# Will this change to a Trainium2 kernel pass its check?

The kernel runs 3 model parts in a row (bertl, mixerl, mpt1b) on the 8 cores of one Trainium2 chip. It is written with Tile and Bass and kept as a source tree under src/, which a build step joins into one file. The check builds it, runs it in the instruction-level simulator with the race detector on, and compares the outputs with a reference. The source before the change passes.

## The change

~~~diff
--- a/src/mpt1b/fold.py
+++ b/src/mpt1b/fold.py
@@ -2,13 +2,14 @@
 from src.common.weave import Done, Idle, Need, Step
 ALU = mybir.AluOpType
 def lane(k):
-    yield Need("mix1_sent")
+    yield Need("columns_b")
+    yield Need("max1")
     g, each = k["g_p"], 4
     for j in range(8):
         w, v = k[f"w_pup{j // each}"][:, j % each, :], k[f"w_pup{2 + j // each}"][:, j % each, :]
         yield Idle("v")
-        k.nc.scalar.mul(v, v, g[:, 8 + j : 9 + j])
+        k.nc.vector.tensor_scalar(out=v, in0=v, scalar1=g[:, 8 + j : 9 + j], scalar2=None, op0=ALU.mult)
         k.nc.vector.scalar_tensor_tensor(out=w, in0=w, scalar=g[:, j : j + 1], in1=v, op0=ALU.mult, op1=ALU.add)
-        yield Step(v=1.2, s=1.2, slack=1.2)
+        yield Step(v=1.6, slack=1.6)
     yield Done("w_pup")
 
~~~

## Review

The diff moves the lane in src/mpt1b/fold.py from waiting on mix1_sent to waiting on columns_b and max1, and moves a multiply from nc.scalar to nc.vector. Where are these three names, and w_pup and g_p, set, signalled and awaited in src/?

~~~text
$ grep -rnE 'mix1_sent|columns_b|max1|w_pup|g_p\b' src
src/mpt1b/mlp.py:11:    yield Need("w_pup")
src/mpt1b/mlp.py:13:    w_up, w_down = Parts(k, "w_pup", 2, K_STEPS), Parts(k, "w_pdown", 4, HIDDEN_TILES)
src/mpt1b/plan.py:4:    **{f"w_pup{n}": Buf((128, 4, 1024), "load", "end" if n < 2 else "chan") for n in range(4)},
src/mpt1b/fold.py:5:    yield Need("mix1_sent")
src/mpt1b/fold.py:6:    g, each = k["g_p"], 4
src/mpt1b/fold.py:8:        w, v = k[f"w_pup{j // each}"][:, j % each, :], k[f"w_pup{2 + j // each}"][:, j % each, :]
src/mpt1b/fold.py:13:    yield Done("w_pup")
src/mpt1b/loads.py:10:    k.stream.add(pieces(k, "w_pup", "mpt1b_w_up"))
src/bertl/loads.py:17:    vectors |= {"b_tu": w["mixerl_b_tu0"], "g_c": w["mixerl_g_c0"], "b_c": w["mixerl_b_c0"], "b_cup": w["mixerl_b_c0up"], "g_p": w["mpt1b_g_m"]}
src/bertl/loads.py:18:    k.keep("columns_b", Columns(k, "b", vectors, nc.gpsimd))
src/bertl/qkv.py:12:    yield Need(f"qk{seg}" if seg == 0 else "max1")
src/bertl/qkv.py:18:        k["columns_b"].flip()
src/bertl/qkv.py:19:        yield Done("columns_b")
src/bertl/oproj.py:35:    yield Need("columns_b")
src/bertl/oproj.py:36:    yield Need("mix1_sent")
src/schedule.py:18:    yield Need("columns_b")
~~~

The grep showed Done columns_b at src/bertl/qkv.py line 19 after a flip, Need max1 at line 12 of that file, Columns built with g_p in src/bertl/loads.py lines 17 and 18, and w_pup buffers in src/mpt1b/plan.py line 4. When does the flip run in src/bertl/qkv.py, and what does it stand behind?

~~~text
$ cat -n src/bertl/qkv.py | sed -n '1,60p'
1	from concourse import mybir
2	from src.bertl.config import HEAD, HEADS, K_STEPS, SCALE, SEG
3	from src.bertl.inputs import flip_tile
4	from src.common.mm import chain_steps
5	from src.common.tokens import SEG_TILES
6	from src.common.weave import Done, Hold, Need, Step
7	ALU, ACT = mybir.AluOpType, mybir.ActivationFunctionType
8	def lane(k):
9	    for seg in range(2):
10	        yield from queries_and_keys(k, seg)
11	def values_lane(k, seg):
12	    yield Need(f"qk{seg}" if seg == 0 else "max1")
13	    k.nc.gpsimd.memset(k.keep(f"vA{seg}", k.buf("vA", seg))[:, :, :, HEAD : HEAD + 1], 1.0)
14	    yield from values(k, seg, 0, 4)
15	    yield from values(k, seg, 4, 1)
16	    yield Done(f"v{seg}", 0.2)
17	    if seg == 1:
18	        k["columns_b"].flip()
19	        yield Done("columns_b")
20	def queries_and_keys(k, seg):
21	    tiles = SEG_TILES[seg]
22	    for n in ("qT", "kT", "qA", "kA"):
23	        k.keep(n + str(seg), k.buf(n, seg))
24	    for n in "qk":
25	        k.nc.gpsimd.memset(k[f"{n}A{seg}"][HEAD:, :, :], 0.0)
26	    k.nc.gpsimd.memset(k[f"kA{seg}"][HEAD : HEAD + 1, :, :], 1.0)
27	    for t in tiles[:4]:
28	        yield flip_tile(k, t)
29	        if seg == 0:
30	            k.warmer.emit(2)
31	    if seg == 0:
32	        k["columns_a"].flip()
33	        k.nc.vector.tensor_scalar(out=k.keep("b_q8", k.buf("b_q8")), in0=k["b_q"], scalar1=SCALE, scalar2=None, op0=ALU.mult)
34	    yield from project(k, "q", seg, 0, 512)
35	    yield from project(k, "k", seg, 0, 512)
36	    yield flip_tile(k, tiles[4])
37	    yield from project(k, "q", seg, 512, 128)
38	    yield from project(k, "k", seg, 512, 128)
39	    yield augment(k, seg)
40	    yield Done(f"qk{seg}", 0.2)
41	def project(k, which, seg, lo, n):
42	    yield Hold("misc", True)
43	    ps, at, w = k.banks.misc(), seg * SEG + lo, k[f"w_{which}"]
44	    yield from chain_steps(k, ps[:, :n], [(w[:, j, :], k["xT"][:, j, at : at + n]) for j in range(K_STEPS)], n, 2 if n > 256 else 8)
45	    bias, scale = (k["b_q8"], SCALE) if which == "q" else (k["b_k"], 1.0)
46	    k.nc.scalar.activation(out=k[f"{which}T{seg}"][:, lo : lo + n], in_=ps[:, :n], func=ACT.Identity, bias=bias, scale=scale)
47	    yield Step(s=0.3 + n / 1200, slack=2.0)
48	    yield Hold("misc", False)
49	def augment(k, seg):
50	    for n in ("q", "k"):
51	        src, dst = k[f"{n}T{seg}"], k[f"{n}A{seg}"]
52	        for h in range(HEADS):
53	            k.nc.gpsimd.tensor_copy(out=dst[:HEAD, h, :], in_=src[h * HEAD : (h + 1) * HEAD, :])
54	    return Step()
55	def values(k, seg, lo, n):
56	    yield Hold("misc", True)
57	    vA, ps = k[f"vA{seg}"], k.banks.misc((128, 4, 128))
58	    for t in range(n):
59	        at = seg * SEG + (lo + t) * 128
60	        yield from chain_steps(k, ps[:, t, :], [(k["xT"][:, j, at : at + 128], k["w_v"][:, j, :]) for j in range(K_STEPS)], 128, 8)
~~~

The flip runs at line 18 of src/bertl/qkv.py, just after values of segment 1 and ahead of Done columns_b at line 19. Columns is named in src/bertl/loads.py line 18. What memory does flip in src/common/columns.py write for g_p, and on which engine?

~~~text
$ cat -n src/common/columns.py | sed -n '1,60p'
1	from concourse import mybir
2	from src.common.stream import Load, issue
3	class Columns:
4	    def __init__(self, k, group, vectors, engine):
5	        self.k, self.raw, self.cols, self.at = k, k.buf(f"rows_{group}"), k.buf(f"cols_{group}"), 0
6	        loads = []
7	        for name, v in vectors.items():
8	            n = v.shape[0] // 128
9	            k.keep(name, self.cols[:, self.at : self.at + n])
10	            loads.append(Load(self.raw[self.at : self.at + n, :], v.rearrange("(j p) -> j p", p=128)))
11	            self.at += n
12	        issue(k, loads, engine)
13	    def flip(self):
14	        k, n = self.k, self.at
15	        ps = k.banks.single((128, 1024), mybir.dt.bfloat16)
16	        k.nc.tensor.transpose(ps[:, :n], self.raw[:n, :], k.consts.eye[:n, :n])
17	        k.nc.vector.tensor_copy(out=self.cols[:, :n], in_=ps[:, :n])
~~~

Lines 5 to 17 of src/common/columns.py showed g_p as a slice of cols_b written by nc.vector at line 17; how long cols_b is kept they did not show. Where are cols_b, max1 and the stream set in src/?

~~~text
$ grep -rnE 'cols_|rows_|Done\(|stream|w_pup|\"max|fold' src
src/mpt1b/norm.py:16:    yield Done("n3_sent")
src/mpt1b/norm.py:17:    yield Done("n3", 2.3, 2.8)
src/mpt1b/mlp.py:11:    yield Need("w_pup")
src/mpt1b/mlp.py:13:    w_up, w_down = Parts(k, "w_pup", 2, K_STEPS), Parts(k, "w_pdown", 4, HIDDEN_TILES)
src/mpt1b/mlp.py:29:        yield Done(f"p{c}", 2.6, 1.5)
src/mpt1b/plan.py:4:    **{f"w_pup{n}": Buf((128, 4, 1024), "load", "end" if n < 2 else "chan") for n in range(4)},
src/mpt1b/fold.py:8:        w, v = k[f"w_pup{j // each}"][:, j % each, :], k[f"w_pup{2 + j // each}"][:, j % each, :]
src/mpt1b/fold.py:13:    yield Done("w_pup")
src/mpt1b/loads.py:1:from src.common.stream import Load
src/mpt1b/loads.py:10:    k.stream.add(pieces(k, "w_pup", "mpt1b_w_up"))
src/mpt1b/loads.py:12:    k.stream.put_off(pieces(k, "w_pdown", "mpt1b_w_down"))
src/bertl/norm_m.py:10:        k.stream.catch_up(6, k.last_stats)
src/bertl/norm_m.py:34:    yield Done("y0_rest")
src/bertl/inputs.py:2:from src.common.stream import Load, issue
src/bertl/plan.py:13:    "rows_a": Buf((16, 128), "load", "proj"),
src/bertl/plan.py:14:    "rows_b": Buf((96, 128), "load", "proj"),
src/bertl/plan.py:15:    "cols_a": Buf((128, 16), "load", "end", F32),
src/bertl/plan.py:16:    "cols_b": Buf((128, 96), "load", "end", F32),
src/bertl/ffn.py:18:    return Done(f"b_{which}{n}", 2.6 if which == "first" else 6.0, 1.45 * (z - a))
src/bertl/ffn.py:33:    yield Done("first_done")
src/bertl/ffn.py:46:    yield Done("b_rest_sent")
src/bertl/scores.py:21:    yield Done(f"max{seg}", 0.1)
src/bertl/loads.py:5:from src.common.stream import Load, by_partition, by_rows, issue
src/bertl/loads.py:26:def load_rows_late(k):
src/bertl/softmax.py:9:        yield Need(f"max{seg}")
src/bertl/softmax.py:19:        yield Done(f"mix{seg}_sent")
src/bertl/softmax.py:20:        yield Done(f"mix{seg}", 3.0, 1.7)
src/bertl/qkv.py:12:    yield Need(f"qk{seg}" if seg == 0 else "max1")
src/bertl/qkv.py:16:    yield Done(f"v{seg}", 0.2)
src/bertl/qkv.py:19:        yield Done("columns_b")
src/bertl/qkv.py:40:    yield Done(f"qk{seg}", 0.2)
src/bertl/oproj.py:47:    yield Done(f"x1_{n}", 2.6, 1.2 + width * 0.075)
src/bertl/oproj.py:52:        yield Done(f"x1c{n}", 1.5)
src/schedule.py:6:from src.mixerl import channel_ffn, channel_norm, fold, loads as mloads, token_mix, token_norm
src/schedule.py:7:from src.mpt1b import fold as pfold, loads as ploads, mlp, norm as pnorm
src/schedule.py:22:    yield fold.fold(k)
src/schedule.py:29:        yield Done("y0_out", 0, 2.9)
src/schedule.py:35:    yield Done("y0_rest_out", 0, 8.5)
src/schedule.py:38:    yield Done("y1_out", 0, 5.7)
src/schedule.py:47:        bloads.load_rows_late(k)
(74 lines in all)
~~~

The grep showed cols_b kept from load to end in src/bertl/plan.py line 16, max1 done at src/bertl/scores.py line 21, and the stream adding w_pup in src/mpt1b/loads.py line 10. Where in src/schedule.py is pfold.lane woven, beside which lanes, and when are the mpt1b loads begun?

~~~text
$ cat -n src/schedule.py | sed -n '1,75p'
1	from concourse import mybir
2	from src.bertl import ffn as bffn, loads as bloads, norm_m, oproj, qkv, scores, softmax
3	from src.common.outputs import gather_out
4	from src.common.warm import Warmer
5	from src.common.weave import Done, Idle, Need, Weaver
6	from src.mixerl import channel_ffn, channel_norm, fold, loads as mloads, token_mix, token_norm
7	from src.mpt1b import fold as pfold, loads as ploads, mlp, norm as pnorm
8	ENGINES = {mybir.EngineType.PE, mybir.EngineType.Activation, mybir.EngineType.DVE, mybir.EngineType.SP}
9	def spine(k):
10	    yield from norm_m.first(k)
11	    yield from token_norm.lane(k)
12	    yield from token_mix.lane(k)
13	    yield from channel_norm.lane(k)
14	def tail(k):
15	    yield from channel_ffn.finish(k, "crit")
16	    yield from pnorm.lane(k)
17	def side_work(k):
18	    yield Need("columns_b")
19	    yield Idle("v")
20	    yield mloads.prepare(k)
21	    yield Idle("v")
22	    yield fold.fold(k)
23	def outputs(k):
24	    y0, y1 = k.outs[0], k.outs[1]
25	    y0_first = (("hx_sent", 0, 1, 2), ("hx_sent", 1, 0, 2), ("delta_sent", 2, 512, 1))
26	    for event, n, row, step in y0_first:
27	        yield Need(event)
28	        gather_out(k, k.buf(f"y0_all_first{n}"), k["y0_first"][32 * n : 32 * n + 32, :], y0, ((2, row, step),))
29	        yield Done("y0_out", 0, 2.9)
30	    yield Need("n3_sent")
31	    yield Need("m_rest_sent")
32	    yield Need("y0_rest")
33	    gather_out(k, k.buf("y0_all_rest"), k["y0_rest"], y0, ((4, 768, 1),))
34	    gather_out(k, k.buf("y1_all_crit"), k["y1_crit"], y1, ((2, 1, 2),))
35	    yield Done("y0_rest_out", 0, 8.5)
36	    yield Need("y1_rest")
37	    gather_out(k, k.buf("y1_all_rest"), k["y1_rest"][32:, :], y1, ((2, 0, 2), (2, 512, 1)))
38	    yield Done("y1_out", 0, 5.7)
39	def run(k):
40	    with k.tc.manual_schedule(engines=ENGINES):
41	        bloads.load_early(k)
42	        k.warmer = Warmer(k)
43	        k.warmer.emit(9)
44	        bloads.load_late(k)
45	        mloads.load_up(k)
46	        ploads.load_up(k)
47	        bloads.load_rows_late(k)
48	        mloads.load_rest(k)
49	        Weaver(k.warmer).run([
50	            spine(k), tail(k), norm_m.rest(k), channel_ffn.finish(k, "rest"), outputs(k), mlp.finish(k),
51	            oproj.lane(k, 0), softmax.lane(k), scores.lane(k, 0), scores.lane(k, 1), oproj.lane(k, 1),
52	            channel_ffn.lane(k, "crit"), channel_norm.residual(k), side_work(k), pfold.lane(k), bffn.lane_first(k),
53	            qkv.lane(k), qkv.values_lane(k, 0), qkv.values_lane(k, 1), bffn.lane_rest(k), channel_ffn.lane(k, "rest"), mlp.lane(k),
54	        ])
~~~

Lines 41 to 54 of src/schedule.py showed ploads.load_up at line 46, ahead of the Weaver, and pfold.lane in the woven list at line 52. Hazard one: the DVE may stand in order at a multiply whose w_pup load is still held back. Hazard two: other tiles may share the bytes of w_pup. What does the stream issue at once, and what holds back a load?

~~~text
$ cat -n src/common/stream.py | sed -n '1,70p'
1	from itertools import groupby
2	from src.common.order import wait_for
3	class Load:
4	    def __init__(self, out, in_, tile=None):
5	        self.out, self.in_, self.tile = out, in_, out if tile is None else tile
6	def issue(k, loads, engine=None):
7	    for x in loads:
8	        (engine or k.nc.sync).dma_start(out=x.out, in_=x.in_)
9	class Stream:
10	    def __init__(self, k, ring=3):
11	        self.k, self.queue, self.n = k, [], 0
12	        self.ring = [k.tc.alloc_semaphore(f"stream{x}") for x in range(ring)]
13	    def add(self, loads, after=None):
14	        for tile, group in groupby(loads, key=lambda x: id(x.tile)):
15	            self.section(list(group), after)
16	    def section(self, loads, after):
17	        k, tile, turns = self.k, loads[0].tile, {}
18	        done = {}
19	        with k.tc.tile_critical(name=f"load{self.n}", done=done) as section:
20	            for x in loads:
21	                landed = self.ring[self.n % len(self.ring)]
22	                self.n += 1
23	                if landed in turns:
24	                    k.nc.sync.wait_ge(landed, 16 * turns[landed])
25	                turns[landed] = turns.get(landed, 0) + 1
26	                k.nc.sync.dma_start(out=x.out, in_=x.in_).then_inc(landed, 16)
27	            done.update({(sem, 16 * n): [tile] for sem, n in turns.items()})
28	        if after is not None:
29	            wait_for(k, section, after, "the links have room then")
30	    def put_off(self, loads):
31	        self.queue += loads
32	    def catch_up(self, n, after):
33	        self.add(self.queue[:n], after)
34	        del self.queue[:n]
35	def by_partition(k, name, weight):
36	    t = k.keep(name, k.buf(name))
37	    return [Load(t, weight.rearrange("(p j) n -> p j n", p=128))]
38	def by_rows(k, name, weight, parts=1, slot=0):
39	    t = k.keep(name, k.buf(name, slot))
40	    view = weight.rearrange("(j p) n -> p j n", p=128)
41	    n = view.shape[1]
42	    step = n // parts
43	    return [Load(t[:, a : a + step, :], view[:, a : a + step, :], t) for a in range(0, n, step)]
~~~

Line 15 of src/common/columns.py takes banks.single for the flip and src/mpt1b/loads.py line 10 adds w_pup to the stream, and src/bertl/loads.py line 18 gives the loads of the raw rows behind cols_b to nc.gpsimd. In what order does src/bertl/loads.py put loads on the queues?

~~~text
$ cat -n src/bertl/loads.py | sed -n '1,50p'
1	from src.bertl.config import SEG_OWN
2	from src.bertl.inputs import load_first, load_rest
3	from src.common.columns import Columns
4	from src.common.rows import load_rows
5	from src.common.stream import Load, by_partition, by_rows, issue
6	from src.common.tokens import OWN, SEG_TILES, own_rows
7	def load_early(k):
8	    w, nc = k.ins, k.nc
9	    x = load_first(k)
10	    wq, wk, wv = (by_partition(k, f"w_{n}", w[f"bertl_w_{n}"]) for n in "qkv")
11	    issue(k, x[:2] + wq + x[2:4] + wk + x[4:] + wv)
12	    k.keep("columns_a", Columns(k, "a", {n: w[f"bertl_{n}"] for n in ("b_q", "b_k", "b_v")}, nc.scalar))
13	    load_rest(k)
14	def load_late(k):
15	    w, nc = k.ins, k.nc
16	    vectors = {n: w[f"bertl_{n}"] for n in ("b_up", "g_a", "b_a")}
17	    vectors |= {"b_tu": w["mixerl_b_tu0"], "g_c": w["mixerl_g_c0"], "b_c": w["mixerl_b_c0"], "b_cup": w["mixerl_b_c0up"], "g_p": w["mpt1b_g_m"]}
18	    k.keep("columns_b", Columns(k, "b", vectors, nc.gpsimd))
19	    issue(k, by_rows(k, "w_o", w["bertl_w_o"], 2))
20	    pid = nc.gpsimd.partition_id()
21	    for seg in range(2):
22	        t = k.keep(f"x_own{seg}", k.buf("x_own", seg))
23	        rows = [Load(t[n * OWN : (n + 1) * OWN, :], own_rows(w["bertl_x"], tile, pid)) for n, tile in enumerate(SEG_TILES[seg])]
24	        issue(k, rows + [Load(t[SEG_OWN : SEG_OWN + 1, :], w["bertl_b_o"][:].partition_broadcast(1))], nc.gpsimd)
25	    issue(k, by_rows(k, "w_up", w["bertl_w_up"]) + by_rows(k, "w_down", w["bertl_w_down"]))
26	def load_rows_late(k):
27	    w = k.ins
28	    load_rows(k, {"row_bd": w["bertl_b_down"]}, 1)
29	    load_rows(k, {"row_gm": w["bertl_g_m"], "row_bm": w["bertl_b_m"]})
~~~

Lines 17 to 29 of src/common/stream.py issue each section on nc.sync and hold it back when after is given; src/bertl/loads.py lines 14 to 18 load cols_b's raw rows on nc.gpsimd. Which buffers share the life ending at chan, in what order do the lives run, and what places them?

~~~text
$ grep -rnE '"chan"|class Buf|LIVES|PHASES|STAGES|phases|def buf|wait_for|def pieces|tile_pool|\.tile\(|release' src
src/mpt1b/plan.py:4:    **{f"w_pup{n}": Buf((128, 4, 1024), "load", "end" if n < 2 else "chan") for n in range(4)},
src/mpt1b/plan.py:8:    "n3_all": Buf((128, 8, 8, ROWS), "chan", "p.down"),
src/mpt1b/loads.py:2:def pieces(k, name, weight):
src/bertl/plan.py:37:    **{f"x1_all{n}": Buf((128, 8, 8, w), A, "chan" if n == 3 else "ffn") for n, w in enumerate(WIDTHS)},
src/bertl/plan.py:38:    "w_up": Buf((128, 8, 512), "load", "chan"),
src/bertl/plan.py:39:    "w_down": Buf((128, 4, 1024), "load", "chan"),
src/bertl/plan.py:44:    "hid_rest": Buf((128, 4, 4, 128), "norm", "chan"),
src/common/arena.py:7:class Buf:
src/common/arena.py:45:        return self.pool.tile(list(b.shape), b.dtype, offset=self.at[name] + slot * b.slot_bytes, name=f"{name}_{self.made}")
src/common/banks.py:9:        return self.pairs.tile([128, 2, 512], F32, tag="pair", name="pair")
src/common/banks.py:11:        return self.singles.tile(list(shape), dtype, tag="single", name="single")
src/common/banks.py:13:        return self.rest.tile(list(shape), dtype, tag="misc", name="misc")
src/common/stream.py:2:from src.common.order import wait_for
src/common/stream.py:29:            wait_for(k, section, after, "the links have room then")
src/common/order.py:2:def wait_for(k, later, earlier, reason):
src/common/program.py:24:    def buf(self, name, slot=0):
src/common/program.py:25:        return self.arena.tile(name, slot)
src/common/program.py:30:        return self.arena.tile(name, self.count(name) % self.arena.buffers[name].slots)
src/plan.py:6:MOMENTS = ("load", "proj", "att", "oproj", "ffn", "ffn5", "norm", "tok", "chan", "mffn", "p.up", "p.down", "end")
src/mixerl/plan.py:3:T, C, Y = "tok", "chan", "mffn"
~~~

The grep showed n3_all born at chan in src/mpt1b/plan.py line 8, MOMENTS in src/plan.py line 6 with load first, and tiles placed at fixed offsets in src/common/arena.py line 45. Does src/common/arena.py let a buffer that starts at chan share bytes with w_pup2 and w_pup3, and does a tile born at load have any earlier tenant?

~~~text
$ cat -n src/common/arena.py | sed -n '1,50p'
1	from dataclasses import dataclass
2	from concourse import mybir
3	BF16, F32 = mybir.dt.bfloat16, mybir.dt.float32
4	ALIGN = 32
5	LIMIT = 206 * 1024
6	@dataclass(frozen=True)
7	class Buf:
8	    shape: tuple
9	    first: str
10	    last: str
11	    dtype: object = BF16
12	    slots: int = 1
13	    @property
14	    def slot_bytes(self):
15	        n = 2 if self.dtype == BF16 else 4
16	        for d in self.shape[1:]:
17	            n *= d
18	        return -(-n // ALIGN) * ALIGN
19	def place(buffers, moments, limit=LIMIT):
20	    when = {m: i for i, m in enumerate(moments)}
21	    span = {n: (when[b.first], when[b.last]) for n, b in buffers.items()}
22	    size = {n: b.slot_bytes * b.slots for n, b in buffers.items()}
23	    placed = {}
24	    for n in sorted(buffers, key=lambda n: (-(span[n][1] - span[n][0]), -size[n], n)):
25	        a, z = span[n]
26	        assert a <= z, f"{n} ends before it begins"
27	        taken = sorted((o, o + size[m]) for m, o in placed.items() if span[m][0] <= z and a <= span[m][1])
28	        at = 0
29	        for lo, hi in taken:
30	            if at + size[n] <= lo:
31	                break
32	            at = max(at, hi)
33	        assert at + size[n] <= limit, f"no room for {n}: {size[n]} bytes at {at}"
34	        placed[n] = at
35	    return placed
36	class Arena:
37	    def __init__(self, k, buffers, moments):
38	        self.buffers, self.at = buffers, place(buffers, moments)
39	        self.pool = k.stack.enter_context(k.tc.sbuf_pool(name="arena", bufs=1))
40	        self.made = 0
41	    def tile(self, name, slot=0):
42	        b = self.buffers[name]
43	        assert 0 <= slot < b.slots, (name, slot)
44	        self.made += 1
45	        return self.pool.tile(list(b.shape), b.dtype, offset=self.at[name] + slot * b.slot_bytes, name=f"{name}_{self.made}")
~~~

Lines 24 to 34 of src/common/arena.py keep buffers with overlapping lives apart, both ends included, so n3_all shares nothing with w_pup2 or w_pup3. Hazard three: src/common/stream.py reuses ring semaphores, with counts restarted per section. How do the docs say tile_critical with done orders that reuse against waiting readers?

~~~text
$ grep -rnE 'tile_critical|done=|\bdone\b.*sem|manual_schedule' docs
(library or docs, not printed)
~~~

The docs grep showed that values in done count from the section's entry and that sections may share a semaphore, at line 147 of docs/trainium-docs/programming-models/02-tile.md, with the ordering shared at line 149. For the ring in src/common/stream.py, what do lines 118 to 165 there promise a DVE reader of w_pup about increments from another section?

~~~text
$ cat -n docs/trainium-docs/programming-models/02-tile.md | sed -n '118,165p'
(library or docs, not printed)
~~~

For a section with done=, line 157 of that page showed Tile keeping one running count per listed semaphore for the life of the context, raising the body's own wait_ge values by the count found at entry, and keeping back an increment while the count of the section before is unfinished; line 153 showed that later code whose order hangs on what the body did with a listed tile waits for that tile's value. Hazard three is taken as closed. src/schedule.py line 5 imports Need, Idle and Weaver. In src/common/weave.py, may several lanes await one event, and can Idle without s block the lane?

~~~text
$ cat -n src/common/weave.py | sed -n '1,80p'
1	from typing import NamedTuple
2	COLUMNS = 1900.0
3	TINY = 0.065
4	class Step(NamedTuple):
5	    pe: float = 0.0
6	    v: float = 0.0
7	    s: float = 0.0
8	    slack: float = 0.0
9	    lag: float = 0.0
10	class Need(NamedTuple):
11	    event: str
12	class Done(NamedTuple):
13	    event: str
14	    lag: float = 0.0
15	    net: float = 0.0
16	class Idle(NamedTuple):
17	    engine: str
18	class Hold(NamedTuple):
19	    kind: str
20	    on: bool
21	def mm(n, columns):
22	    return n * max(columns / COLUMNS, TINY)
23	class Lane:
24	    def __init__(self, work):
25	        self.work, self.ready, self.need, self.last = work, 0.0, None, 0.0
26	class Weaver:
27	    def __init__(self, idle, begin=4.5, warm=17.0, slow=1.6):
28	        self.now, self.clock, self.events, self.net = begin, {"v": begin, "s": begin}, {}, 0.0
29	        self.warm, self.slow, self.idle, self.held = warm, slow, idle, set()
30	    def start(self, lane):
31	        if lane.need is None:
32	            return lane.ready
33	        if isinstance(lane.need, Hold):
34	            return None if lane.need.on and lane.need.kind in self.held else lane.ready
35	        if isinstance(lane.need, Idle):
36	            return max(lane.ready, self.clock[lane.need.engine])
37	        at = self.events.get(lane.need.event)
38	        return None if at is None else max(lane.ready, at)
39	    def step(self, lane):
40	        if isinstance(lane.need, Hold):
41	            (self.held.add if lane.need.on else self.held.discard)(lane.need.kind)
42	        lane.need = None
43	        try:
44	            op = next(lane.work)
45	        except StopIteration:
46	            return False
47	        if isinstance(op, (Need, Idle, Hold)):
48	            lane.need = op
49	        elif isinstance(op, Done):
50	            at = max(self.now, lane.last)
51	            if op.net:
52	                at = self.net = max(self.net, at) + op.net
53	            self.events[op.event] = at + op.lag
54	        else:
55	            self.now += op.pe * (self.slow if self.now < self.warm else 1.0)
56	            lane.last = self.now
57	            for e, cost in (("v", op.v), ("s", op.s)):
58	                if cost:
59	                    self.clock[e] = max(self.clock[e], self.now) + cost
60	                    lane.last = max(lane.last, self.clock[e])
61	            lane.ready = max(self.now, lane.last - op.slack) + op.lag
62	        return True
63	    def run(self, works):
64	        lanes = [Lane(w) for w in works]
65	        while lanes:
66	            starts = [(self.start(x), x) for x in lanes]
67	            lane = next((x for at, x in starts if at is not None and at <= self.now), None)
68	            if lane is None:
69	                known = [at for at, _ in starts if at is not None]
70	                assert known, f"lanes wait for {[x.need for x in lanes]}"
71	                self.idle.fill(self.now, min(known))
72	                self.now = min(known)
73	            elif not self.step(lane):
74	                lanes.remove(lane)
~~~

Lines 37 to 38 and 53 of src/common/weave.py answered that an event stays in the table and several lanes may await it; lines 35 to 36 showed that Idle waits for a clock time, so it cannot block for ever. Still unread are, among others, src/mpt1b/loads.py beyond the grep lines, src/bertl/softmax.py and src/mixerl/plan.py. Does the changed kernel pass the check?

## Verdict

1. The change starts the fold after columns_b and max1 instead of mix1_sent, and moves the multiply of v from nc.scalar to nc.vector.
2. Read of g_p: it is a slice of cols_b (src/common/columns.py line 9), kept from load to end (src/bertl/plan.py line 16) and written by nc.vector at line 17. src/bertl/qkv.py lines 18 and 19 flip before Done columns_b, so the new Need puts the fold behind the write. Closed.
3. Shared bytes: w_pup starts at load, the first of MOMENTS, and src/common/arena.py line 27 separates overlapping lives, both ends included, so n3_all lies elsewhere. Closed for these tiles; later tenants were not listed.
4. Load of w_pup: src/mpt1b/loads.py line 10 adds it to the stream without after, and src/schedule.py line 46 does so before the Weaver. With done=, Tile makes later code whose order hangs on what the body did with a listed tile wait for that tile's value, and keeps back an increment of a listed semaphore while the count of the section before is unfinished, so a shared ring semaphore is not ambiguous. Closed.
5. Blocking: max1 is awaited by values_lane already and w_pup only in src/mpt1b/mlp.py line 11, so the events form no cycle; src/common/weave.py keeps events, and Idle is a time. The DVE may stall on a load, which likely costs time only.
6. Open, with low weight: the fold's new place shifts the other lanes' emitted order, and their tile lives were not all read. The heaviest risk, g_p read too early, is covered, so the kernel likely passes.

Forecast: passes.

## The check

~~~text
tile_stack_bertl_mixerl_mpt1b.py: 48 modules, 1285 lines
Relative error of output 0 in the simulator: 3.813e-03
Relative error of output 1 in the simulator: 5.069e-03
Relative error of output 2 in the simulator: 5.803e-03
1 passed
~~~

## What the pass rests on

The check passed, with relative errors of 3.813e-03, 5.069e-03 and 5.803e-03. Safety likely rests most on Need columns_b, which puts the fold behind the flip that writes g_p. The earlier grep put Done max at src/bertl/scores.py line 21. What nc.vector work and Weaver cost stand around max1 there?

~~~text
$ cat -n src/bertl/scores.py | sed -n '1,60p'
1	from concourse import mybir
2	from src.bertl.config import HEAD, HEADS, SEG
3	from src.common.weave import Done, Need, Step
4	ALU, AXIS = mybir.AluOpType, mybir.AxisListType
5	HALF = SEG // 2
6	def lane(k, seg):
7	    yield Need(f"qk{seg}")
8	    mx, mx1, negm = k.buf("mx", seg), k.buf("mx1", seg), k.buf("negm", seg)
9	    for t in range(5):
10	        for r in range(2):
11	            yield tile_max(k, seg, mx, t, r)
12	    k.nc.vector.tensor_tensor(out=mx1, in0=mx[:, :, :, 0], in1=mx[:, :, :, 1], op=ALU.max)
13	    k.nc.vector.tensor_scalar(out=negm, in0=mx1, scalar1=-1.0, scalar2=None, op0=ALU.mult)
14	    yield Step(v=0.3)
15	    for h in range(HEADS):
16	        ps = k.banks.misc((128, SEG), mybir.dt.bfloat16)
17	        for t in range(5):
18	            k.nc.tensor.transpose(ps[HEAD : HEAD + 1, t * 128 : (t + 1) * 128], negm[:, t, h : h + 1], k.consts.eye)
19	        k.nc.scalar.copy(out=k[f"qA{seg}"][HEAD : HEAD + 1, h, :], in_=ps[HEAD : HEAD + 1, :])
20	        yield Step(pe=0.35, s=0.75, slack=0.7)
21	    yield Done(f"max{seg}", 0.1)
22	def tile_max(k, seg, mx, t, r):
23	    nc, qT, kT = k.nc, k[f"qT{seg}"], k[f"kT{seg}"]
24	    banks = [k.banks.single() for _ in range(HEADS)]
25	    for h, ps in enumerate(banks):
26	        rows = slice(h * HEAD, (h + 1) * HEAD)
27	        nc.tensor.matmul(ps[:, :HALF], lhsT=qT[rows, t * 128 : (t + 1) * 128], rhs=kT[rows, r * HALF : (r + 1) * HALF], start=True, stop=True)
28	    for h, ps in enumerate(banks):
29	        nc.vector.tensor_reduce(out=mx[:, t, h, r : r + 1], in_=ps[:, :HALF], axis=AXIS.X, op=ALU.max)
30	    return Step(pe=0.35, v=0.9, slack=0.75)
~~~

src/common/columns.py line 17 was seen to write cols_b only within flip, so a fold emitted earlier would read g_p with no write before it. How does the Tile library treat a read of a tile that nothing has written yet: a refusal at the build, or a fault at the run?

~~~text
$ grep -rnE 'uninitiali[sz]ed|never written|before (it is|it was|any) writ|unwritten|not been written|read.*before.*writ' lib/concourse
(library or docs, not printed)
~~~

Lines 12 to 20 of src/bertl/scores.py showed the scores lane's last nc.vector work for a segment ahead of its transposes, so the DVE clock is likely past at max1. lib/concourse/bass_interp_rust.pyi lines 453 to 465 showed the simulator raising by default on unwritten bytes. Without Need columns_b, does the fold read g_p ahead of the flip?

Need columns_b keeps the fold in src/mpt1b/fold.py behind line 17 of src/common/columns.py, where nc.vector writes cols_b, of which g_p is a slice. With max1 alone, pfold.lane stands ahead of qkv.values_lane in src/schedule.py lines 52 and 53, and the flip comes after the values of segment 1. The first multiply on nc.vector is then likely emitted before the flip and reads bytes of cols_b that nothing has written.

~~~diff
--- a/src/mpt1b/fold.py
+++ b/src/mpt1b/fold.py
@@ -2,7 +2,6 @@
 from src.common.weave import Done, Idle, Need, Step
 ALU = mybir.AluOpType
 def lane(k):
-    yield Need("columns_b")
     yield Need("max1")
     g, each = k["g_p"], 4
     for j in range(8):
~~~

Bad read: the build likely succeeds, and the simulator reports an uninitialized read of cols_b by a fold instruction on the vector engine, at src/mpt1b/fold.py line 10 after the patch.

~~~text
tile_stack_bertl_mixerl_mpt1b.py: 48 modules, 1284 lines
E   concourse.bass_interp.WorkerFailure: Worker process crashed during simulation: 1 (exit code 1), 2 (exit code 1), 3 (exit code 1), 4 (exit code 1), 5 (exit code 1), 6 (exit code 1), 7 (exit code 1), 8 (exit code 1)
E   Worker 1 raised RuntimeError: Attempt to read data for sbuf tensor cols_b_16_156 (id: 21) accessed memory that's uninitialized [len(self.mem_ids) = 165]
E   caused by RuntimeError: in instruction I-863: OpDebugInfo(OpDebugInfoData { op_name: None, tensorizer_id: None, filename: Some("tile_stack_bertl_mixerl_mpt1b.py"), lineno: Some(1127), bass_funcname: Some("mpt1b_fold__lane"), kernel_name: Some("test_tile_stack_bertl_mixerl_mpt1b:timed_kernel"), 
E   (The other workers' errors are in this exception's `raised`, and on stderr.)
1 failed
~~~

## Why

In src/mpt1b/fold.py, the lane's Need("columns_b") holds the fold until the event that src/bertl/qkv.py line 19 gives, after the flip at line 18. That flip writes cols_b on nc.vector at src/common/columns.py line 17, and g_p is a slice of cols_b. The changed kernel passed. With that one line removed and max1 kept, worker 1 raised an uninitialized read of cols_b_16_156 in mpt1b_fold__lane. The runs do not isolate the move of the multiply to nc.vector, nor whether max1 is needed beside columns_b. To carry away: the fold's reads of g_p failed when max1 alone gated the lane, and held both with columns_b beside max1 and, in the source before the change, with mix1_sent in place of both.

Read before the verdict: src/bertl/qkv.py:1-60, src/common/columns.py:1-60, src/schedule.py:1-75, src/common/stream.py:1-70, src/bertl/loads.py:1-50, src/common/arena.py:1-50, docs/trainium-docs/programming-models/02-tile.md:118-165, src/common/weave.py:1-80.
